# Will this change to a Trainium2 kernel pass its check?

The kernel runs 3 model parts in a row (gemma, jetmoe, whisper) on the 8 cores of one Trainium2 chip. It is written with Tile and Bass and kept as a source tree under src/, which a build step joins into one file. The check builds it, runs it in the instruction-level simulator with the race detector on, and compares the outputs with a reference. The source before the change passes.

## The change

~~~diff
--- a/src/whisper/body.py
+++ b/src/whisper/body.py
@@ -74,13 +74,13 @@
     k.vn = k.tile("w_out", "vn", [128, NF, 320])
     k.late = late_weights(k)
     order = """
-        row_tables late_constants K11 T20 T21 load_middle:0 M0 own K20 residual1 norms K30 load_middle:1
-        T40 K31 fold_cq
+        row_tables late_constants K11 T20 T21 M0 own K20 residual1 load_middle:0 norms K30 K31 load_middle:1 T40
+        T41 fold_cq
     """
     play_units(k, order)
     k.bg.loads += k.late
     order = """
-        T41 M2 spread_cq K40 swap_k:0:4 T50 T51 K41 cross_q K50- K51- M4- v_bias- swap_cq q_tiles settle swap_k:4:6
+        M2 spread_cq K40 swap_k:0:4 T50 T51 cross_q K41 K50- swap_cq K51- M4- v_bias- q_tiles settle swap_k:4:6
     """
     play_units(k, order)
     k.kv_banks[:] = KV_BANKS[1]
~~~

## Review

The diff moves load_middle:0, load_middle:1, K31, T40, T41, K41 and swap_cq within the two order strings of src/whisper/body.py. This look reads around that hunk: what is played before and after those units?

~~~text
$ cat -n src/whisper/body.py | sed -n '40,118p'
40	    q_tiles=cross_q_tiles, qc_tile=cross_qc_tile, swap_v=swap_v, cross_scores=cross_scores,
41	    cross_softmax=cross_softmax, norm=cross_norm, turn_cross=cross_transpose, spread_norm=cross_spread,
42	)
43	def first_stages(k):
44	    first_vectors(k)
45	    small_loads(k)
46	def connect(k):
47	    received = k.received_tiles()
48	    k.ex = open_exchange(k, received, SENDS, 1, "b", patient=False)
49	    k.seen = [t for t in received if t is not k.OUT]
50	def self_attention(k, finish):
51	    k.nc.scalar.preload_act_table_set("natural_log_exp_and_others")
52	    k.lnA, out = feature_columns(k, "tokens", k.rowsA, "lnA", "lnA", F32, NK)
53	    ln1_normalize(k)
54	    out()
55	    keep_warm(k, 5, 4)
56	    ln1_transpose(k)
57	    finish()
58	    keep_warm(k, 2, 4)
59	    constants(k)
60	    qkv_bias(k)
61	    out = residual_columns(k)
62	    project_qkv(k, 0)
63	    project_qkv(k, 1)
64	    out()
65	    more_constants(k)
66	    evacuate_qk(k)
67	    order = """
68	        swap_c project:2 turn T00 T01 scores:0 scores:1 take_v k_bias K00a K01a warm:2:0 softmax:0 softmax:1
69	        turn_p:0:1 warm:1:0 mix:0:1 gather_O K00b turn_c load_next T10 scores:2 T11 softmax:2 K01b K10 turn_p:2
70	        warm:1:4 mix:2 gather_C
71	    """
72	    play_units(k, order)
73	def keys(k):
74	    k.vn = k.tile("w_out", "vn", [128, NF, 320])
75	    k.late = late_weights(k)
76	    order = """
77	        row_tables late_constants K11 T20 T21 load_middle:0 M0 own K20 residual1 norms K30 load_middle:1
78	        T40 K31 fold_cq
79	    """
80	    play_units(k, order)
81	    k.bg.loads += k.late
82	    order = """
83	        T41 M2 spread_cq K40 swap_k:0:4 T50 T51 K41 cross_q K50- K51- M4- v_bias- swap_cq q_tiles settle swap_k:4:6
84	    """
85	    play_units(k, order)
86	    k.kv_banks[:] = KV_BANKS[1]
87	    second_residual(k)
88	def values(k):
89	    k.bg.rate = 2
90	    order = """
91	        V00 V01 V10 V11 settle swap_v:0:2 cross_scores:0 qc_tile cross_softmax:0
92	        V20 V21 settle swap_v:2:3 cross_scores:1 cross_softmax:1
93	    """
94	    play_units(k, order)
95	    k.nc.scalar.preload_act_table_set("gelu_apprx_tanh_and_others")
96	    order = """
97	        V30 V31 settle swap_v:3:4 V40- V41- settle swap_v:4:5 norm:0 V50- V51- settle swap_v:5:6
98	        turn_cross:0:0 turn_cross:1:0 turn_cross:0:1 turn_cross:1:1 warm:1:6
99	    """
100	    play_units(k, order)
101	    cross_mix(k, [(g, f) for g in range(2) for f in range(4)] + [(0, 4), (1, 4)])
102	    play_units(k, "norm:1 spread_norm warm:1:6")
103	    cross_mix(k, [(0, 5), (1, 5)], last=True)
104	    cross_out(k)
105	    gather_cmix(k)
106	def mlp_and_output(k, collect, stores):
107	    keep_warm(k, 6, 6)
108	    fold_up(k, (0, 1, 2))
109	    co_projection(k, lambda: keep_warm(k, 2, 3))
110	    fold_up(k, (3, 4))
111	    k.stream.behind(k.bg.loads, k.mark["x2s"])
112	    stores[0]()
113	    final_residual(k)
114	    keep_warm(k, 4, 6)
115	    mlp(k, lambda: k.ex.in_arms(collect()))
116	    stores[1]()
117	    exchange_partials(k)
118	    k.ex.settle()
~~~

The read showed both order strings, with load_middle before M0 at line 77 and kv_banks switched at line 86. It did not show which tiles or banks the units use, nor how names resolve. Following play_units, load_middle, kv_banks, swap_cq, fold_cq, cross_q and swap_k from those lines: where is each defined and used?

~~~text
$ grep -rnE 'play_units|load_middle|kv_banks|KV_BANKS|swap_cq|fold_cq|def cross_q|swap_k\b|v_bias|q_tiles|def settle|spread_cq|late_weights|residual1' src
src/whisper/body.py:12:from src.whisper.cross_kv import kv_units, swap_k, swap_v
src/whisper/body.py:13:from src.whisper.cross_q import cross_q, cross_q_tiles, cross_qc_tile, fold_cq, spread_cq, swap_cq
src/whisper/body.py:14:from src.whisper.loads import first_loads, first_vectors, late_weights, next_loads, small_loads
src/whisper/body.py:16:from src.whisper.plan import KV_BANKS
src/whisper/body.py:21:from src.whisper.vectors import constants, late_constants, mask, more_constants, qkv_bias, row_tables
src/whisper/body.py:23:def play_units(k, order):
src/whisper/body.py:27:    o_projection(k, lambda: play_units(k, "K21 T30"), lambda: play_units(k, "T31"))
src/whisper/body.py:30:def load_middle(k, n):
src/whisper/body.py:32:def settle_units(k):
src/whisper/body.py:38:    gather_C=gather_mixC, residual1=first_residual, residual2=second_residual, load_middle=load_middle,
src/whisper/body.py:39:    settle=settle_units, fold_cq=fold_cq, spread_cq=spread_cq, cross_q=cross_q, swap_cq=swap_cq, swap_k=swap_k,
src/whisper/body.py:40:    q_tiles=cross_q_tiles, qc_tile=cross_qc_tile, swap_v=swap_v, cross_scores=cross_scores,
src/whisper/body.py:60:    qkv_bias(k)
src/whisper/body.py:72:    play_units(k, order)
src/whisper/body.py:75:    k.late = late_weights(k)
src/whisper/body.py:77:        row_tables late_constants K11 T20 T21 load_middle:0 M0 own K20 residual1 norms K30 load_middle:1
src/whisper/body.py:78:        T40 K31 fold_cq
src/whisper/body.py:80:    play_units(k, order)
src/whisper/body.py:83:        T41 M2 spread_cq K40 swap_k:0:4 T50 T51 K41 cross_q K50- K51- M4- v_bias- swap_cq q_tiles settle swap_k:4:6
src/whisper/body.py:85:    play_units(k, order)
src/whisper/body.py:86:    k.kv_banks[:] = KV_BANKS[1]
src/whisper/body.py:94:    play_units(k, order)
src/whisper/body.py:100:    play_units(k, order)
src/whisper/body.py:102:    play_units(k, "norm:1 spread_norm warm:1:6")
src/whisper/cross_q.py:7:def fold_cq(k):
src/whisper/cross_q.py:19:def spread_cq(k):
src/whisper/cross_q.py:25:def cross_q(k):
src/whisper/cross_q.py:33:def swap_cq(k):
src/whisper/cross_q.py:39:def cross_q_tiles(k):
src/whisper/cross_q.py:45:def cross_qc_tile(k):
src/whisper/cross_kv.py:6:from src.whisper.plan import KV_BANKS
src/whisper/cross_kv.py:65:    k.kv_banks = list(KV_BANKS[0])
src/whisper/cross_kv.py:67:        k.kv_banks.append(k.kv_banks.pop(0))
src/whisper/cross_kv.py:68:        return k.kv_banks[-1]
src/whisper/cross_kv.py:69:    units = dict(zip(("k_bias", "norms", "own", "v_bias"), vector_units(k, bank)))
src/whisper/cross_kv.py:82:def swap_k(k, lo, hi):
src/whisper/plan.py:27:KV_BANKS = ([2, 3, 4], [6, 7])
src/whisper/vectors.py:44:def qkv_bias(k):
src/whisper/vectors.py:70:    def v_bias():
src/whisper/vectors.py:74:    return k_bias, norms, own, v_bias
(43 lines in all)
~~~

The grep printed 40 of its 43 lines: the bank rotation sits at src/whisper/cross_kv.py:65-68 with lists from src/whisper/plan.py:27. Following it: what does each K, T and M unit read and write, and which units take a bank from the rotation?

~~~text
$ cat -n src/whisper/cross_kv.py | sed -n '1,80p'
1	from src.common.hw import ACT, ALU, BF16, DVE, F32, P, ts
2	from src.common.order import Background
3	from src.common.products import accumulate, combine, take, take_shifted, transpose_all
4	from src.common.vectors import feature_blocks
5	from src.whisper.config import HF, NF, NK
6	from src.whisper.plan import KV_BANKS
7	from src.whisper.vectors import vector_units
8	def frames(f):
9	    return slice(P * f, P * f + P)
10	def transposes(k, f, half):
11	    def unit():
12	        ps = k.psum("memT", [P, 5, P], BF16, half)
13	        mem = feature_blocks(k.mem[f][:], NK)[:, ts(half, 5), :]
14	        last = transpose_all(k.nc, k.c.ident[:], [(ps[:, a, :], mem[:, a, :]) for a in range(5)])
15	        dst = k.memT[:, 5 * half : 5 * half + 5, frames(f)]
16	        return last, lambda: take(k.nc, (DVE, ACT)[half], dst, ps[:])
17	    return unit
18	def k_heads(k, f, n, bank):
19	    cell = {}
20	    dst, bias = k.kn[:, HF * n + P * f : HF * n + P * f + P], k.b_ckf[:, n : n + 1]
21	    cols = slice(192 * n, 192 * n + 128)
22	    def multiply(half):
23	        pairs = [(k.w_ck[half][:, a, cols], k.memT[:, 5 * half + a, frames(f)]) for a in range(5)]
24	        return accumulate(k.nc, cell["ps"][:], pairs, start=half == 0, stop=half == 1)
25	    def first():
26	        cell["ps"] = k.psum(bank(), [P, P])
27	        return multiply(0), None
28	    def second():
29	        last, ps = multiply(1), cell["ps"]
30	        return last, lambda: take_shifted(k.nc, (DVE, ACT)[n], dst, ps[:], bias)
31	    def whole():
32	        first()
33	        return second()
34	    return first, second, whole
35	def k_middle(k, f, bank):
36	    def unit():
37	        ps = k.psum(bank(), [P, P])
38	        for a in range(NK):
39	            for b in range(2):
40	                k.nc.tensor.matmul(
41	                    ps[64 * b : 64 * b + 64, :], lhsT=k.w_ck[a // 5][:, a % 5, 128:192],
42	                    rhs=k.memT[:, a, frames(f + b)], start=a == 0, stop=a == NK - 1,
43	                )
44	        def out():
45	            for b in range(2):
46	                rows = slice(64 * b, 64 * b + 64)
47	                take_shifted(k.nc, ACT, k.kco[0:64, frames(f + b)], ps[rows, :], k.b_ckf[rows, 2:3])
48	        return None, out
49	    return unit
50	def v_frames(k, f, bank):
51	    cell = {}
52	    def multiply(half):
53	        pairs = [(k.memT[:, a, frames(f)], k.w_cv[a // 5][:, a % 5, :]) for a in range(5 * half, 5 * half + 5)]
54	        return accumulate(k.nc, cell["ps"][:], pairs, start=half == 0, stop=half == 1)
55	    def first():
56	        cell["ps"] = k.psum(bank(), [P, 320])
57	        return multiply(0), None
58	    def second():
59	        last, ps = multiply(1), cell["ps"]
60	        return last, lambda: combine(k.nc, k.vn[:, f, :], ps[:], k.b_cvb[:], ALU.add)
61	    return first, second
62	def kv_units(k):
63	    k.kco = k.tile("vectors", "kco", [P, HF])
64	    k.b_ckf = k.tile("vectors", "b_ckf", [P, 3], F32)
65	    k.kv_banks = list(KV_BANKS[0])
66	    def bank():
67	        k.kv_banks.append(k.kv_banks.pop(0))
68	        return k.kv_banks[-1]
69	    units = dict(zip(("k_bias", "norms", "own", "v_bias"), vector_units(k, bank)))
70	    for f in range(NF):
71	        v = v_frames(k, f, bank)
72	        for n in range(2):
73	            units[f"T{f}{n}"] = transposes(k, f, n)
74	            for part, unit in zip(("a", "b", ""), k_heads(k, f, n, bank)):
75	                units[f"K{f}{n}{part}"] = unit
76	            units[f"V{f}{n}"] = v[n]
77	        if f % 2 == 0:
78	            units[f"M{f}"] = k_middle(k, f, bank)
79	    return Background(k.stream, units, reads)
80	def reads(name):
~~~

The same grep placed fold_cq, spread_cq, cross_q, swap_cq and cross_q_tiles at src/whisper/cross_q.py:7-45. Following the moved swap_cq and fold_cq: which tiles, banks and exchanges do they use, and which unit must precede which?

~~~text
$ cat -n src/whisper/cross_q.py | sed -n '1,60p'
1	import concourse.bass as bass
2	from src.common.hw import ACT, DVE, F32
3	from src.common.products import accumulate, product, scaled_sum, take, turned
4	from src.common.vectors import split_high_low
5	from src.whisper.columns import token_stats
6	from src.whisper.config import CW, NA, NB, NK, T, TC
7	def fold_cq(k):
8	    nc = k.nc
9	    rows = k.psum("cq_rows", [2, CW])
10	    pairs = [(k.lnB[:, a, 0:2], k.w_cq[:, a, :]) for a in range(NK)] + [(k.second[:], k.b_cq[:])]
11	    accumulate(nc, rows[:], pairs)
12	    full = k.tile("tokens", "cqrows", [2, CW], F32)
13	    take(nc, DVE, full[:], rows[:])
14	    k.cq_rows = k.tile("tokens", "cqrows_hilo", [2, 2, CW])
15	    split_high_low(nc, [k.cq_rows[:, n, :] for n in range(2)], full[:])
16	    k.row_of = k.tile("tokens", "row_of", [2, 2, T])
17	    for n in range(2):
18	        take(nc, DVE, k.row_of[:, n, :], k.c.ident[0:2, n : n + 1].broadcast_to([2, T]))
19	def spread_cq(k):
20	    ps = k.psum("cq_spread", [T, 2, CW])
21	    for n in range(2):
22	        accumulate(k.nc, ps[:, n, :], [(k.row_of[:, n, :], k.cq_rows[:, part, :]) for part in range(2)])
23	    k.cq_gb = k.tile("tokens", "cq_gb", [T, 2, CW], F32)
24	    take(k.nc, ACT, k.cq_gb[:], ps[:])
25	def cross_q(k):
26	    ps = k.psum("cq", [T, CW])
27	    accumulate(k.nc, ps[:], [(k.X1[:, a, :], k.w_cq[:, a, :]) for a in range(NK)])
28	    minus_mean, rstd = token_stats(k, k.ST1, "ln2")
29	    tmp = k.tile("tokens", "cq_tmp", [T, CW], F32)
30	    scaled_sum(k.nc, tmp[:], k.cq_gb[:, 0, :], minus_mean, ps[:])
31	    k.cq = k.tile("tokens", "cq", [T, CW])
32	    scaled_sum(k.nc, k.cq[:], tmp[:], rstd, k.cq_gb[:, 1, :])
33	def swap_cq(k):
34	    def moves(parity):
35	        at = (128, 0)[parity]
36	        half = slice(32 * parity, 32 * parity + 32)
37	        return [(flip, [(k.cqc[:, half], k.cq[:, at : at + 32])]) for flip in (1, 0)]
38	    k.ex.pair(moves)
39	def cross_q_tiles(k):
40	    pt = turned(k, "cqT", [k.cq[:, bass.ds(k.o_at, 128)]])[:, 0, :]
41	    for tile, n, tokens in ((k.QA, NA, slice(0, NA)), (k.QB, NB, slice(NA, T))):
42	        for h in range(2):
43	            p = slice(64 * h, 64 * h + 64)
44	            take(k.nc, DVE, tile[p, n * h : n * h + n], pt[p, tokens])
45	def cross_qc_tile(k):
46	    ptc = k.psum("cqcT", [64, TC])
47	    product(k.nc, ptc[:], k.cqc[:], k.c.ident[:T, bass.ds(k.t_at, TC)])
48	    take(k.nc, DVE, k.QC[0:64, 2 * NB : 120], ptc[:])
~~~

The two looks showed a rotating bank for the K, M and V products (lines 26, 37, 56), memT psum per half (line 12), and named psum tiles cq_rows, cq_spread and cq. They left open which waits order a unit's output. Background, imported at cross_kv.py:2, plays these units: how does it defer outputs, and what does the dash suffix do?

~~~text
$ cat -n src/common/order.py | sed -n '1,80p'
1	def run(steps, count=None):
2	    while count is None or count > 0:
3	        try:
4	            next(steps)
5	        except StopIteration:
6	            return
7	        if count is not None:
8	            count -= 1
9	def play(k, order, stages, steps=(), background=None):
10	    for word in order.split():
11	        name, *args = word.rstrip("*-").split(":")
12	        if name in steps:
13	            run(steps[name], None if word.endswith("*") else 1)
14	        elif background is not None and name in background.units:
15	            background.unit(name, load=not word.endswith("-"))
16	        else:
17	            stages[name](k, *(int(arg) if arg.isdigit() else arg for arg in args))
18	class Background:
19	    def __init__(self, stream, units, reads):
20	        self.stream, self.units, self.reads = stream, units, reads
21	        self.evacuate, self.pending, self.last = None, None, None
22	        self.loads, self.rate = [], 1
23	    def unit(self, name, load=True):
24	        assert self.pending not in self.reads(name), (self.pending, name)
25	        last, evacuate = self.units.pop(name)()
26	        self.settle()
27	        self.evacuate, self.pending, self.last = evacuate, name, last or self.last
28	        if self.loads and load:
29	            self.stream.behind(self.loads[: self.rate], self.last)
30	            del self.loads[: self.rate]
31	    def settle(self):
32	        if self.evacuate:
33	            self.evacuate()
34	        self.evacuate, self.pending = None, None
~~~

cross_kv.py:6 and body.py:86 take KV_BANKS from src/whisper/plan.py, which the grep put at line 27. Possible hazards: shared PSUM banks among KV units, memT halves, cq_rows, cq_spread and cq; a queue order changed by load_middle; a swap_cq exchange that waits. Where does the plan place these PSUM names and pools?

~~~text
$ cat -n src/whisper/plan.py | sed -n '1,75p'
1	from src.common.arena import SLOT, area
2	REGIONS = dict(
3	    frames=area("D3"),
4	    memT=area("H0"),
5	    w_cv=area("D2", SLOT, 6400),
6	    frames_last=area("D0", 4768, SLOT),
7	    w_v=area("D2", 0, 3840),
8	    more=area("D2", 3840, 4352),
9	    vectors=area("F", 0, 11264),
10	    w_cq=area("H2", 19520, 3200),
11	    w_out=area("H1"),
12	    w_down=area("C", 0, 12800),
13	    probs=area("D1"),
14	    far=area("F G", 13920, 10656),
15	    near=area("A B", 0, 5120),
16	    tokens=area("H2", 0, 19520),
17	    x1=area("C", 12800, 5184),
18	    x2=area("D0", 4768 + SLOT, 5472),
19	)
20	BANKS = dict(
21	    lnA=5, hT=7, hT_act=5, b_qkv=2, x_columns=3, qk=6, v=7, qkT=5, qkcT=7, scores=(6, 5, 7), pT=6, mix=5,
22	    x_new=(5, 6), gram=7,
23	    memT=(0, 1), cq_rows=0, cq_spread=5, cq=7, cqT=7, cqcT=5,
24	    cross_scores=(0, 3), cross_pT=(0, 1, 3, 4), norm=0, cross_mix=(2, 5),
25	    up_rows=4, up=(0, 1, 2, 3, 4), down=(7, 5, 0), token_row=6, x_rows=7, reduced=4,
26	)
27	KV_BANKS = ([2, 3, 4], [6, 7])
~~~

The first look showed load_middle, settle and swap_k only as unit names, and the grep put play_units, load_middle and settle_units at src/whisper/body.py:23-32. What do they do, and when does o_projection at line 27 play K21, T30 and T31?

~~~text
$ cat -n src/whisper/body.py | sed -n '1,42p'
1	from src.common.exchange import open_exchange
2	from src.common.hw import F32
3	from src.common.order import play
4	from src.common.products import keep_warm
5	from src.common.vectors import feature_columns
6	from src.whisper.columns import residual, residual_columns
7	from src.whisper.config import NF, NK
8	from src.whisper.cross_attn import (
9	    co_projection, cross_mix, cross_norm, cross_out, cross_scores, cross_softmax, cross_spread, cross_transpose,
10	    gather_cmix,
11	)
12	from src.whisper.cross_kv import kv_units, swap_k, swap_v
13	from src.whisper.cross_q import cross_q, cross_q_tiles, cross_qc_tile, fold_cq, spread_cq, swap_cq
14	from src.whisper.loads import first_loads, first_vectors, late_weights, next_loads, small_loads
15	from src.whisper.mlp import exchange_partials, final_residual, fold_up, gather_output, mlp, reduce_columns
16	from src.whisper.plan import KV_BANKS
17	from src.whisper.self_attn import (
18	    evacuate_qk, evacuate_v, gather_mixC, gather_mixO, ln1_normalize, ln1_transpose, o_projection, project_qkv,
19	    self_mix, self_mix_transpose, self_scores, self_softmax, self_transposes, self_transposes_c, swap_c,
20	)
21	from src.whisper.vectors import constants, late_constants, mask, more_constants, qkv_bias, row_tables
22	SENDS = 20
23	def play_units(k, order):
24	    play(k, order, STAGES, background=k.bg)
25	def first_residual(k):
26	    k.res1 = residual(k, k.xb, 4, 0, "x1")
27	    o_projection(k, lambda: play_units(k, "K21 T30"), lambda: play_units(k, "T31"))
28	def second_residual(k):
29	    k.res2 = residual(k, k.x1f, 5, 2, "x2", more=6)
30	def load_middle(k, n):
31	    k.stream.behind(k.middle_loads[n], k.bg.last)
32	def settle_units(k):
33	    k.bg.settle()
34	STAGES = dict(
35	    warm=keep_warm, more_constants=more_constants, row_tables=row_tables, late_constants=late_constants,
36	    load_next=next_loads, swap_c=swap_c, project=project_qkv, take_v=evacuate_v, turn=self_transposes, turn_c=self_transposes_c,
37	    scores=self_scores, softmax=self_softmax, turn_p=self_mix_transpose, mix=self_mix, gather_O=gather_mixO,
38	    gather_C=gather_mixC, residual1=first_residual, residual2=second_residual, load_middle=load_middle,
39	    settle=settle_units, fold_cq=fold_cq, spread_cq=spread_cq, cross_q=cross_q, swap_cq=swap_cq, swap_k=swap_k,
40	    q_tiles=cross_q_tiles, qc_tile=cross_qc_tile, swap_v=swap_v, cross_scores=cross_scores,
41	    cross_softmax=cross_softmax, norm=cross_norm, turn_cross=cross_transpose, spread_norm=cross_spread,
42	)
~~~

Order.py showed each unit runs before the previous output is emitted (lines 25-27); body.py:30-31 ties load_middle to bg.last, and body.py:27 plays K21, T30 and T31 inside residual1. Order is what moves load_middle:0 behind T30 and T31. Which data do middle_loads hold, and where are stream.behind, pair, mem, w_cq and b_cq defined?

~~~text
$ grep -rnE 'middle_loads|def behind|def pair|k\.mem\b|w_cq\b|b_cq\b|def psum|k\.second\b|class Stream|class Exchange|def open_exchange|lnB\b|late_loads' src
src/whisper/body.py:31:    k.stream.behind(k.middle_loads[n], k.bg.last)
src/whisper/cross_q.py:10:    pairs = [(k.lnB[:, a, 0:2], k.w_cq[:, a, :]) for a in range(NK)] + [(k.second[:], k.b_cq[:])]
src/whisper/cross_q.py:27:    accumulate(k.nc, ps[:], [(k.X1[:, a, :], k.w_cq[:, a, :]) for a in range(NK)])
src/whisper/cross_kv.py:13:        mem = feature_blocks(k.mem[f][:], NK)[:, ts(half, 5), :]
src/whisper/config.py:16:    for n in ("w_q", "w_k", "w_v", "w_o", "w_cq", "w_co", "w_up"):
src/whisper/config.py:18:    for n in ("b_q", "b_k", "b_v", "b_o", "b_cq", "b_co", "b_up", "b_down"):
src/whisper/mlp.py:13:        pairs = [(k.w_up[:, a, m::NM], k.lnB[:, a, 2:4]) for a in range(NK)] + [(k.b_up[:, m::NM], k.second[:])]
src/whisper/mlp.py:107:    look_back(k.nc, *k.mem, *k.w_ck, *k.w_qkv, k.w_oO, k.w_oC, k.rowsB, k.rowsO, k.b_cv, k.b_cq, k.b_up)
src/whisper/plan.py:10:    w_cq=area("H2", 19520, 3200),
src/whisper/vectors.py:13:    k.second = k.tile("tokens", "second", [1, 2])
src/whisper/vectors.py:14:    nc.vector.memset(k.second[:, 0:1], 0.0)
src/whisper/vectors.py:15:    nc.vector.memset(k.second[:, 1:2], 1.0)
src/whisper/vectors.py:61:        k.lnB, out = feature_columns(k, "tokens", k.rowsB, "lnB", bank(), BF16, NK)
src/whisper/loads.py:18:    k.b_cq = k.tile("vectors", "b_cq_row", [1, CW])
src/whisper/loads.py:23:    rest += [(k.b_cv[:], row(ins["b_cv"][:])), (k.b_cq[:], row(ins["b_cq"][:])), (k.b_up[:], row(ins["b_up"][:]))]
src/whisper/loads.py:24:    k.stream.section("small", [*loads, Load([k.rowsO, k.b_cv, k.b_cq, k.b_up], rest)])
src/whisper/loads.py:29:    k.mem = [tile("frames", f"mem{f}", [P, D]) for f in range(3)]
src/whisper/loads.py:34:    k.mem += [tile("memT", "mem3", [P, D])] + [tile("frames_last", f"mem{f}", [P, D]) for f in (4, 5)]
src/whisper/loads.py:40:        return load(k.mem[f], memr[:, f])
src/whisper/loads.py:49:    k.middle_loads = [[mem(4), mem(5)], halves(k.w_cv, wcv)]
src/whisper/loads.py:54:    k.w_cq = k.tile("w_cq", "w_cq", [P, NK, CW])
src/whisper/loads.py:55:    k.middle_loads[0].insert(1, load(k.w_cq, runs(ins["w_cq"][:, :])))
src/gemma/mlp.py:6:def pairs(k, name, g, t, j):
src/common/stream.py:13:class Stream:
src/common/stream.py:31:    def behind(self, loads, after):
src/common/exchange.py:5:def open_exchange(k, outs, sends, lanes, stream, patient=True):
src/common/exchange.py:12:class Exchange:
src/common/exchange.py:62:    def pair(self, moves, beside=()):
src/common/program.py:25:    def psum(self, use, shape, dtype=F32, turn=0):
~~~

The grep showed middle_loads[0] holds mem4, w_cq and mem5 and middle_loads[1] the w_cv halves (loads.py:49, 55), so T30 reads another load, mem3 at line 34. Following these lines: in which regions do they land, which other loads share a queue, and what do late_weights and next_loads queue?

~~~text
$ cat -n src/whisper/loads.py | sed -n '1,80p'
1	from src.common.hw import N_CORES, P
2	from src.common.stream import Load, load, load_in_steps
3	from src.common.vectors import row, runs, tiles_of
4	from src.whisper.config import CW, D, HF, IN_FLIGHT, NK, NM, UP
5	def first_vectors(k):
6	    ins = k.ins
7	    k.rowsA = k.tile("vectors", "rowsA", [2, D])
8	    k.b_qkv = k.tile("vectors", "b_qkv", [1, 3, CW])
9	    k.b_ck = k.tile("vectors", "b_ck_row", [1, 320])
10	    pieces = [(k.rowsA[n : n + 1], row(ins[s][:])) for n, s in enumerate(("g_a", "b_a"))]
11	    pieces += [(k.b_qkv[:, n], row(ins["b_" + s][:])) for n, s in enumerate("qkv")]
12	    k.stream.aside(*pieces, (k.b_ck[:], row(ins["b_ck"][:])))
13	def small_loads(k):
14	    ins = k.ins
15	    k.rowsB = k.tile("vectors", "rowsB", [4, D])
16	    k.rowsO = k.tile("vectors", "rowsO", [3, CW])
17	    k.b_cv = k.tile("vectors", "b_cv_row", [1, 320])
18	    k.b_cq = k.tile("vectors", "b_cq_row", [1, CW])
19	    k.b_up = k.tile("vectors", "b_up_row", [1, UP])
20	    rows = [(k.rowsB[n : n + 1], row(ins[s][:])) for n, s in enumerate(("g_c", "b_c", "g_m", "b_m"))]
21	    loads = [Load([k.rowsB], rows)]
22	    rest = [(k.rowsO[n : n + 1], row(ins[s][:])) for n, s in enumerate(("b_o", "b_co", "b_down"))]
23	    rest += [(k.b_cv[:], row(ins["b_cv"][:])), (k.b_cq[:], row(ins["b_cq"][:])), (k.b_up[:], row(ins["b_up"][:]))]
24	    k.stream.section("small", [*loads, Load([k.rowsO, k.b_cv, k.b_cq, k.b_up], rest)])
25	def first_loads(k, after):
26	    ins, tile = k.ins, k.tile
27	    k.w_qkv = [tile(region, "w_" + n, [P, NK, CW]) for n, region in (("q", "memT"), ("k", "memT"), ("v", "w_v"))]
28	    k.w_oC = tile("w_v", "w_oC", [P, 2, CW])
29	    k.mem = [tile("frames", f"mem{f}", [P, D]) for f in range(3)]
30	    k.w_ck = [tile("frames", f"w_ck{n}", [P, 5, 320]) for n in range(2)]
31	    k.kn = tile("frames", "kn", [P, 2 * HF])
32	    k.memT = tile("memT", "memT", [P, NK, HF])
33	    k.w_cv = [tile("w_cv", f"w_cv{n}", [P, 5, 320]) for n in range(2)]
34	    k.mem += [tile("memT", "mem3", [P, D])] + [tile("frames_last", f"mem{f}", [P, D]) for f in (4, 5)]
35	    k.w_oO = tile("frames_last", "w_oO", [P, N_CORES, CW])
36	    memr = tiles_of(ins["mem"][:, :])
37	    wck, wcv = runs(ins["w_ck"][:, :]), runs(ins["w_cv"][:, :])
38	    wo = ins["w_o"][:, :].rearrange("(i r) c -> r i c", r=320)
39	    def mem(f):
40	        return load(k.mem[f], memr[:, f])
41	    def halves(tiles, src):
42	        return [load(t, src[:, 5 * n : 5 * n + 5]) for n, t in enumerate(tiles)]
43	    qkv = [load(w, runs(ins["w_" + s][:, :])) for w, s in zip(k.w_qkv, "qkv")]
44	    mid = ins["w_o"][:, :].rearrange("(i r) c -> i r c", r=320)[:, 128:192].rearrange("i (s q) c -> i s (q c)", q=2)
45	    w_o = [Load([k.w_oO], [(k.w_oO[:, 0::2], wo[0:128]), (k.w_oO[:, 1::2], wo[192:320])])]
46	    w_o += [load(k.w_oC, mid, k.w_oC[:].rearrange("p q c -> p (q c)"))]
47	    k.stream.section("ld_whisper", [*qkv, mem(0), *halves(k.w_ck, wck), mem(1)], after=after)
48	    k.next_loads = [mem(2), *w_o, mem(3)]
49	    k.middle_loads = [[mem(4), mem(5)], halves(k.w_cv, wcv)]
50	def next_loads(k):
51	    k.stream.section("ld_whisper2", k.next_loads, after=k.mark["swapped"], in_flight=lambda i: IN_FLIGHT)
52	def late_weights(k):
53	    ins = k.ins
54	    k.w_cq = k.tile("w_cq", "w_cq", [P, NK, CW])
55	    k.middle_loads[0].insert(1, load(k.w_cq, runs(ins["w_cq"][:, :])))
56	    k.w_coO = k.tile("w_out", "w_coO", [P, N_CORES, CW])
57	    k.w_coC = k.tile("w_out", "w_coC", [64, 4, CW])
58	    wco = ins["w_co"][:, :].rearrange("(i r) c -> r i c", r=320)
59	    k.w_up = k.tile("w_out", "w_up_sb", [P, NK, UP])
60	    k.w_down = k.tile("w_down", "w_down_sb", [P, NM, D])
61	    wd = runs(ins["w_down"][:, :])
62	    co = [(k.w_coO[:, 0::2], wco[0:128]), (k.w_coO[:, 1::2], wco[192:320]), (k.w_coC[:], wco[128:192])]
63	    up = load_in_steps(k.w_up, runs(ins["w_up"][:, :]), 1)
64	    halves = [(m, slice(lo, lo + 640)) for m in range(NM) for lo in (0, 640)]
65	    down = [(k.w_down[:, m, at], wd[:, m, at]) for m, at in halves]
66	    return [Load([], [piece]) for piece in [*co, *up.pieces, *down]]
~~~

The same grep placed Stream and behind at src/common/stream.py:13-31, and body.py:31 hands it bg.last. A stream queue that orders loads could block when load_middle:0 moves later. What does behind wait for?

~~~text
$ cat -n src/common/stream.py | sed -n '1,75p'
1	from typing import NamedTuple
2	from src.common.hw import SP, engine
3	from src.common.sync import section, start_after
4	SLOTS = 24
5	class Load(NamedTuple):
6	    tiles: list
7	    pieces: list
8	def load(tile, src, dst=None):
9	    return Load([tile], [(tile[:] if dst is None else dst, src)])
10	def load_in_steps(tile, src, step):
11	    cuts = [slice(i, i + step) for i in range(0, src.shape[1], step)]
12	    return Load([tile], [(tile[:, cut], src[:, cut]) for cut in cuts])
13	class Stream:
14	    def __init__(self, tc, sems):
15	        self.tc, self.nc, self.sems = tc, tc.nc, sems
16	        self.slots = sems.ring("load", SLOTS)
17	        self.turn = 0
18	    def section(self, name, loads, after=None, in_flight=lambda i: SLOTS):
19	        sync, pieces, count = self.nc.sync, [], [0] * SLOTS
20	        with section(self.tc, name, after) as done:
21	            for tiles, parts in loads:
22	                for dst, src in parts:
23	                    slot, self.turn = self.turn, (self.turn + 1) % SLOTS
24	                    count[slot] += 16
25	                    i, at = len(pieces), (self.slots[slot], count[slot])
26	                    done(*at, *tiles)
27	                    pieces.append(at)
28	                    if i >= in_flight(i):
29	                        sync.wait_ge(*pieces[i - in_flight(i)])
30	                    sync.dma_start(out=dst, in_=src).then_inc(at[0], 16)
31	    def behind(self, loads, after):
32	        for n, (dst, src) in enumerate(piece for _, pieces in loads for piece in pieces):
33	            start = self.nc.sync.dma_start(out=dst, in_=src)
34	            if n == 0:
35	                start_after(self.tc, start.ins, after, "keep bulk loads out of the exchange's way")
36	    def aside(self, *pieces):
37	        for dst, src in pieces:
38	            self.nc.scalar.dma_start(out=dst, in_=src)
39	    def store(self, *pieces, which=SP):
40	        for dst, src in pieces:
41	            engine(self.nc, which).dma_start(out=dst, in_=src)
~~~

The grep placed pair at src/common/exchange.py:62, which swap_cq calls at cross_q.py:38, and that call now falls between K50 and K51. What does pair wait on, which semaphores does it use, and does its place among the other exchanges matter?

~~~text
$ cat -n src/common/exchange.py | sed -n '1,80p'
1	from concourse.kernels.custom_comms import collective
2	from src.common.hw import ALL, ALU, N_CORES, POOL
3	from src.common.topology import arms, increments_to_root
4	RING = 34
5	def open_exchange(k, outs, sends, lanes, stream, patient=True):
6	    program = k.program
7	    n = sends + lanes if program.exchanges else RING
8	    assert sends + lanes <= RING
9	    program.exchanges += 1
10	    block = k.tc.collective(replica_groups=ALL, shared_outs=[o[:] for o in outs], sems=n, stream=stream)
11	    return Exchange(k.tc, block, n - sends - lanes, sends, patient)
12	class Exchange:
13	    def __init__(self, tc, block, spare, sends, patient):
14	        self.tc, self.block, self.patient = tc, block, patient
15	        self.cc = block.__enter__()
16	        slots = list(self.cc.sems)[spare:]
17	        self.arrivals, self.lanes = slots[:sends], slots[sends:]
18	        self.unread = []
19	    def _begin(self, tracked):
20	        lane = None
21	        if tracked:
22	            lane = self.lanes.pop(0)
23	            self.lanes.append(lane)
24	            while self.patient and any(u[0] is lane for u in self.unread):
25	                self._settle_oldest()
26	        return self.arrivals.pop(0), lane
27	    def _sent(self, lane=None, count=0, srcs=()):
28	        if lane is not None:
29	            self.unread.append((lane, count, list(srcs)))
30	        if self.block is not None:
31	            self.block.__exit__(None, None, None)
32	            self.block = None
33	    def meet(self, *outs):
34	        self.cc.wait_entry_barrier(synchronizes=[o[:] for o in outs])
35	        self._sent()
36	    def everyone(self, dst, src, repeat=None, tracked=True, later=False, **pattern):
37	        arrived, lane = self._begin(tracked)
38	        if repeat is not None:
39	            pattern["repeat"] = repeat
40	        inc = self.cc.remote_dma_broadcast_einops(dst, src, remote_sem=arrived, local_sem=lane, **pattern)
41	        self._sent(lane, self.tc.nc.gpsimd.remote_dma_broadcast_local_sem_inc, [src])
42	        if later:
43	            return arrived, inc, dst
44	        self.arrive((arrived, inc, dst))
45	    def gather(self, dst, src):
46	        self.everyone(dst, src, _pattern("R p -> S p R", src))
47	    def gather_rows(self, dst, src):
48	        self.everyone(dst, src, _pattern("R p -> S (R p)", src))
49	    def gather_in_turn(self, dst, src):
50	        self.everyone(dst, src, _pattern("R i -> S (i R)", src))
51	    def scatter(self, dst, src, **how):
52	        return self.everyone(dst, src, rearrange=_pattern("R (S i) -> S i R", src), **how)
53	    def scatter_rows(self, dst, src, **how):
54	        sizes = dict(i=src.shape[0] // N_CORES)
55	        return self.everyone(dst, src, rearrange=_pattern("R (S i) -> S (R i)", src), sizes=sizes, **how)
56	    def scatter_blocks(self, dst, src, **how):
57	        i, blocks = src.shape[0] // N_CORES, src.rearrange("p (c f) -> p c f", c=N_CORES)
58	        return self.everyone(dst, blocks, rearrange="R (S i) c f -> S (c i) R f", sizes=dict(i=i), **how)
59	    def arrive(self, arrival):
60	        slot, inc, dst = arrival
61	        self.cc.wait_inc(slot, inc, acquire=[dst])
62	    def pair(self, moves, beside=()):
63	        arrived, lane = self._begin(True)
64	        share = 16 // len(moves(0))
65	        for core in arms(self.tc, [POOL]):
66	            self.cc.remote_dma_fused(
67	                [
68	                    core.transfer(core.rank ^ flip, range(n * share, (n + 1) * share), pieces, arrived)
69	                    for n, (flip, pieces) in enumerate(moves(core.rank % 2))
70	                ],
71	                local_sem=lane,
72	            )
73	            for issue in beside:
74	                issue(core)
75	        every = [piece for parity in range(2) for _, pieces in moves(parity) for piece in pieces]
76	        self._sent(lane, 16, [src for _, src in every])
77	        self.cc.wait_inc(arrived, 16, acquire=[dst for dst, _ in every])
78	    def to_root(self, parts, everyone=False):
79	        self.in_arms(self.sends_to_root(parts, everyone))
80	        self._sent()
~~~

The Background code at order.py:24 asserts that the pending unit is not in reads(name), and cross_kv.py:80 begins reads without its body; swap_k starts at line 82. Which units does each name read, and which kn and kco frames and exchange does swap_k use?

~~~text
$ cat -n src/whisper/cross_kv.py | sed -n '78,120p'
78	            units[f"M{f}"] = k_middle(k, f, bank)
79	    return Background(k.stream, units, reads)
80	def reads(name):
81	    return {f"T{name[1]}{half}" for half in range(2)} if name[0] in "KMV" else set()
82	def swap_k(k, lo, hi):
83	    at = slice(P * lo, P * hi)
84	    def moves(parity):
85	        other = (1 - parity) * HF
86	        return [(1, [(k.kx[:, at], k.kn[:, other + P * lo : other + P * hi]), (k.kcr[0:64, at], k.kco[0:64, at])])]
87	    k.ex.pair(moves)
88	def swap_v(k, lo, hi):
89	    tiles = range(lo, hi)
90	    def moves(parity):
91	        own, other = (0, 192) if parity == 0 else (192, 0)
92	        to_sibling = [(k.vr[:, f, 0:128], k.vn[:, f, other : other + 128]) for f in tiles]
93	        to_sibling += [(k.vr[:, f, 128:192], k.vn[:, f, 128:192]) for f in tiles]
94	        return [(1, to_sibling), (0, [(k.vo[:, f, :], k.vn[:, f, own : own + 128]) for f in tiles])]
95	    k.ex.pair(moves)
~~~

The lines answered most of the questions: mem4, w_cq and mem5 form middle_loads[0] (loads.py:49, 55), behind issues them on sync after one given instruction (stream.py:31-35), pair takes the next arrival slot (exchange.py:26, 63), and reads covers K, M and V names (cross_kv.py:80-81). Bodies of start_after, residual, o_projection, vector_units and psum were not read. Does the changed kernel pass the check?

## Verdict

1. The change plays load_middle:0 after residual1, K31 and T41 earlier, cross_q before K41, and swap_cq after K50.
2. Late evacuation: order.py:24-27 runs a unit, then emits the previous output. K31 now has K30 pending, M2 has T41, K41 has T51 and K50 has K41. With cross_kv.py:80-81 none trips the assert. M2 also reads frame 3 (cross_kv.py:42), whose T31 came out long before.
3. Bank 0 is shared by memT half 0 and cq_rows (plan.py:23) and weighs most. T41 emits the output of T40 before fold_cq takes bank 0; the pending T41 holds bank 1. T51 holds bank 1 while cross_q uses bank 7.
4. K and M units rotate over banks 2, 3 and 4 (plan.py:27), with one output pending, so the next unit takes another bank.
5. Loads: mem4, w_cq and mem5 now start behind T31 (body.py:27, 31), still ahead of T40, fold_cq and T50 in program order; T30 reads mem3, from another list (loads.py:48). No cycle appears. The w_cv load stays ahead of V00.
6. Exchange: swap_k:0:4, swap_cq, swap_k:4:6 keep their order, so each takes the same arrival slot as before (exchange.py:26), and pair sends and waits on that one slot (exchange.py:63, 68, 77). k.cq is written before swap_cq, and frames 0 to 3 of kn and kco are out before the first swap.
7. Late loads: one unit fewer takes a load; the remainder is issued at body.py:111, before mlp.
8. Still open: start_after, psum and vector_units were not read; likely harmless.

Forecast: passes.

## The check

~~~text
tile_stack_gemma_jetmoe_whisper_b.py: 50 modules, 3231 lines
Relative error of output 0 in the simulator: 8.000e-03
Relative error of output 1 in the simulator: 9.049e-03
Relative error of output 2 in the simulator: 1.021e-02
1 passed
~~~

## What the pass rests on

The changed kernel passed with relative errors of at most 1.021e-02, so the forecast held. Its safety rests likely on T41 standing between T40 and fold_cq, which share bank 0 (plan.py:23). The grep placed psum at src/common/program.py:25: what does it do when a bank is taken?

~~~text
$ cat -n src/common/program.py | sed -n '1,60p'
1	from src.common.arena import Arena, Map
2	from src.common.constants import Constants
3	from src.common.hw import BF16, F32, engine
4	from src.common.stream import Stream
5	from src.common.sync import Semaphores
6	class Program:
7	    def __init__(self, tc, ins, outs, sbuf, psum):
8	        self.tc, self.nc, self.ins, self.outs = tc, tc.nc, ins, outs
9	        self.arena, self.sems, self.exchanges = Arena(sbuf, psum), Semaphores(tc), 0
10	        self.stream, self.constants = Stream(tc, self.sems), Constants(self)
11	        self.ranks = {}
12	    def rank(self, which):
13	        if which not in self.ranks:
14	            self.ranks[which] = engine(self.nc, which).partition_id()
15	        return self.ranks[which]
16	class Layer:
17	    def __init__(self, program, name, out, regions, banks):
18	        self.program, self.tc, self.nc = program, program.tc, program.nc
19	        self.stream, self.sems, self.c = program.stream, program.sems, program.constants
20	        self.ins = {key[len(name) + 1 :]: value for key, value in program.ins.items() if key.startswith(name + "_")}
21	        self.out = out
22	        self.map = Map(program.arena, name, regions, banks)
23	    def tile(self, region, name, shape, dtype=BF16):
24	        return self.map.tile(region, name, shape, dtype)
25	    def psum(self, use, shape, dtype=F32, turn=0):
26	        return self.map.bank(use, shape, dtype, turn)
27	    def free(self, *regions):
28	        self.map.free(*regions)
~~~

The read showed that psum hands on to map.bank (program.py:25-26), but those lines did not show what becomes of the former tile. Map and Arena come from src/common/arena.py (program.py:1). How does Arena place a tile?

~~~text
$ grep -rnE . src/common/arena.py
1:from math import prod
2:from src.common.hw import BANK, BF16, BYTES, F32
3:SBUF_BYTES = 212832
4:GRAIN = 32
5:SLOT = 8192
6:AREAS = dict(
7:    constants=2080,
8:    A=4576,
9:    B=3840,
10:    C=17984,
11:    D0=18432,
12:    D1=18432,
13:    D2=18432,
14:    D3=18432,
15:    E=9216,
16:    F=18432,
17:    G=9216,
18:    H0=24576,
19:    H1=24576,
20:    H2=24576,
21:)
22:def area(names, at=0, size=None):
23:    order, names = list(AREAS), names.split()
24:    first = order.index(names[0])
25:    assert order[first : first + len(names)] == names, names
26:    whole = sum(AREAS[name] for name in names)
27:    size = whole - at if size is None else size
28:    assert at + size <= whole, (names, at, size)
29:    return sum(AREAS[name] for name in order[:first]) + at, size
30:assert sum(AREAS.values()) <= SBUF_BYTES
31:class Arena:
32:    def __init__(self, sbuf, psum):
33:        self.sbuf, self.psum = sbuf, psum
34:        self.live = []
35:        self.held = {}
36:        self.banks = 0
37:    def place(self, owner, lo, hi, name, shape, dtype):
38:        for a, b, other, tile in self.live:
39:            assert hi <= a or b <= lo, f"{owner} {name} [{lo}, {hi}) would land on {other} {tile} [{a}, {b})"
40:        self.live.append((lo, hi, owner, name))
(77 lines in all)
~~~

Program.py:9 builds Arena from a sbuf and a psum object that the read did not describe. Where in lib/concourse does tile.py speak of releases, overlapping tiles, or conflicting and uninitialized reads?

~~~text
$ grep -rnE 'potentially conflicting|uninitialized|overlap|released|release\(|def alloc' lib/concourse/tile.py
(library or docs, not printed)
~~~

The arena grep showed the sbuf bookkeeping to line 40 of 77, and the place rule, but not bank. What does bank in the rest of arena.py do on a second take of a bank?

~~~text
$ cat -n src/common/arena.py | sed -n '37,77p'
37	    def place(self, owner, lo, hi, name, shape, dtype):
38	        for a, b, other, tile in self.live:
39	            assert hi <= a or b <= lo, f"{owner} {name} [{lo}, {hi}) would land on {other} {tile} [{a}, {b})"
40	        self.live.append((lo, hi, owner, name))
41	        return self.sbuf.tile(list(shape), dtype, name=f"{owner[0]}_{name}", offset=lo)
42	    def release(self, owner):
43	        self.live = [one for one in self.live if one[2] != owner]
44	    def bank(self, bank, shape, dtype, name):
45	        n = -(-prod(shape[1:]) * BYTES[dtype] // BANK)
46	        taken = self.held.keys() & set(range(bank, bank + n))
47	        assert not taken, f"{name} on banks {taken}, which {self.held} hold"
48	        self.banks += 1
49	        return self.psum.tile(list(shape), dtype, name=f"{name}_{self.banks}", offset=bank * BANK)
50	class Map:
51	    def __init__(self, arena, layer, regions, banks=()):
52	        self.arena, self.layer, self.regions, self.banks = arena, layer, regions, dict(banks)
53	        self.used = dict.fromkeys(regions, 0)
54	    def tile(self, region, name, shape, dtype=BF16):
55	        (base, size), at = self.regions[region], self.used[region]
56	        n = (prod(shape[1:]) * BYTES[dtype] + GRAIN - 1) // GRAIN * GRAIN
57	        assert at + n <= size, f"{self.layer} {region} is full at {name}: {at} + {n} > {size}"
58	        self.used[region] = at + n
59	        return self.arena.place((self.layer, region), base + at, base + at + n, name, shape, dtype)
60	    def free(self, *regions):
61	        for region in regions:
62	            self.used[region] = 0
63	            self.arena.release((self.layer, region))
64	    def close(self):
65	        self.free(*self.regions)
66	        self.let_go()
67	    def hold(self, banks, shape, dtype=F32):
68	        tiles = [self.arena.bank(bank, shape, dtype, f"{self.layer}_held") for bank in banks]
69	        self.arena.held |= dict.fromkeys(banks, self.layer)
70	        return tiles
71	    def let_go(self, *banks):
72	        for bank in banks or [bank for bank, layer in self.arena.held.items() if layer == self.layer]:
73	            del self.arena.held[bank]
74	    def bank(self, use, shape, dtype=F32, turn=0):
75	        banks = self.banks[use] if isinstance(use, str) else use
76	        bank = banks if isinstance(banks, int) else banks[turn % len(banks)]
77	        return self.arena.bank(bank, shape, dtype, f"{self.layer}_{use if isinstance(use, str) else 'bank'}")
~~~

Arena.bank at arena.py:44-49 refuses only held banks and otherwise asks self.psum for a tile at that offset. If cq_rows is taken while the output of T40 is still due, when does the pool count the memT tile as released, and what waits for that?

~~~text
$ grep -rnE '(tile slot|slot|offset=|fixed offset|last use|last access|auto.?release|released).*(wait|release|read|tile|slot)' docs
(library or docs, not printed)
~~~

The grep pointed to docs/trainium-docs/programming-models/02-tile.md:48, on tiles placed by offset on the same bytes: the first write to one waits for the last use of those written there earlier. So bank 0 rests partly on Tile itself. The pending output of T51 is another case: K41 is the background unit between T51 and K50, as before the change. What does the check report when K50 runs before the output of T51 is emitted?

Order guards memT frame 5. T51 leaves its copy to memT pending (order.py:25-27), and in the changed order K41 is the unit that emits it before K50 multiplies that frame (cross_kv.py:23). The patch plays K50 ahead of K41 and drops the assert of order.py:24, which would otherwise stop the build on this order. The matmul of K50 then stands in program order before the write of half 1 of memT frame 5, and it should read bytes not yet written through memT.

~~~diff
--- a/src/common/order.py
+++ b/src/common/order.py
@@ -21,7 +21,7 @@
         self.evacuate, self.pending, self.last = None, None, None
         self.loads, self.rate = [], 1
     def unit(self, name, load=True):
-        assert self.pending not in self.reads(name), (self.pending, name)
+        # the pending output is not checked against the reads of this unit
         last, evacuate = self.units.pop(name)()
         self.settle()
         self.evacuate, self.pending, self.last = evacuate, name, last or self.last
--- a/src/whisper/body.py
+++ b/src/whisper/body.py
@@ -80,7 +80,7 @@
     play_units(k, order)
     k.bg.loads += k.late
     order = """
-        M2 spread_cq K40 swap_k:0:4 T50 T51 cross_q K41 K50- swap_cq K51- M4- v_bias- q_tiles settle swap_k:4:6
+        M2 spread_cq K40 swap_k:0:4 T50 T51 cross_q K50- K41 swap_cq K51- M4- v_bias- q_tiles settle swap_k:4:6
     """
     play_units(k, order)
     k.kv_banks[:] = KV_BANKS[1]
~~~

Bad read: the build likely succeeds, and the simulator stops at the K50 matmul on memT frame 5, half 1, with a message that the bytes are uninitialized or potentially conflicting with another tensor.

~~~text
tile_stack_gemma_jetmoe_whisper_b.py: 50 modules, 3231 lines
E   concourse.bass_interp.WorkerFailure: Worker process crashed during simulation: 2 (exit code 1), 3 (exit code 1), 4 (exit code 1), 6 (exit code 1)
E   Worker 2 raised RuntimeError: Attempt to read data for sbuf tensor whisper_memT_6909 (id: 295) accessed memory that's potentially conflicting with
E     - jetmoe_ring7_2805 (debug: Some(OpDebugInfo(OpDebugInfoData { op_name: None, tensorizer_id: None, filename: Some("tile_stack_gemma_jetmoe_whisper_b.py"), lineno: Some(69), bass_funcname: Some("common_arena__Arena.place"), kernel_name: Some("test_tile_stack_gemma_jetmoe_whisper_b:timed_kernel"), 
E    [len(self.mem_ids) = 396]
E   caused by RuntimeError: in instruction I-9951: OpDebugInfo(OpDebugInfoData { op_name: None, tensorizer_id: None, filename: Some("tile_stack_gemma_jetmoe_whisper_b.py"), lineno: Some(564), bass_funcname: Some("common_products__accumulate"), kernel_name: Some("test_tile_stack_gemma_jetmoe_whisper_b:timed_kernel"), 
E   (The other workers' errors are in this exception's `raised`, and on stderr.)
1 failed
~~~

## Why

In src/common/order.py:25-27, a background unit runs before the previous unit's pending output is emitted. In the changed order of src/whisper/body.py, K41 stands between T51 and K50, so T51's copy into k.memT is emitted before K50 reads frame 5 (src/whisper/cross_kv.py:15-16, 23). The changed kernel passed. With K50 ahead of K41 and the assert of order.py:24 removed, a read of whisper_memT in accumulate stopped as potentially conflicting with jetmoe_ring7. That fits a read ahead of T51's copy, though the message names neither K50 nor the frame. The runs do not isolate the moved loads, swap_cq or bank 0.

The orders with K41 between T51 and K50, before and after the change, passed; the order with only cross_q between them, assert removed, failed.

Read before the verdict: src/whisper/body.py:40-118, src/whisper/cross_kv.py:1-80, src/whisper/cross_q.py:1-60, src/common/order.py:1-80, src/whisper/plan.py:1-75, src/whisper/body.py:1-42, src/whisper/loads.py:1-80, src/common/stream.py:1-75, src/common/exchange.py:1-80, src/whisper/cross_kv.py:78-120.
